# Will this change to a Trainium2 kernel pass its check?

The kernel runs 3 model parts in a row (whispe, codegen350, persimmon) on the 8 cores of one Trainium2 chip. It is written with Tile and Bass and kept as a source tree under src/, which a build step joins into one file. The check builds it, runs it in the instruction-level simulator with the race detector on, and compares the outputs with a reference. The source before the change passes.

## The change

~~~diff
--- a/src/codegen350/tables.py
+++ b/src/codegen350/tables.py
@@ -1,10 +1,13 @@
 from src.codegen350.config import AUG0
 from src.common.kit import BF
+from src.common.stream import landed
+from src.whispe.config import load
 def widen(K):
     S, m = K.sem, K.mem
     K.pool.wait_ge(S.aug, AUG0)
-    for x, raw in enumerate((m.rcos, m.rsin)):
+    for x, (raw, name) in enumerate(((m.rcos, "rcos"), (m.rsin, "rsin"))):
         K.pool.memset(m.wide[:, x], 1.0 - x).then_inc(S.t2, 1)
+        K.pool.wait_ge(*landed(K, load(name)))
         K.pool.wait_ge(S.t2, x + 1)
         for h in range(2):
             for e in range(2):
@@ -12,9 +15,9 @@
     ins.then_inc(S.t2, 1)
 def turn(K):
     S, m = K.sem, K.mem
-    out = m.bank(7).bitcast(BF)
+    out = m.bank(5).bitcast(BF)
     K.pe.wait_ge(S.t2, 3)
-    K.pe.wait_ge(S.mq, 3)
+    K.pe.wait_ge(S.ex, 18)
     for x in range(2):
         for i in range(4):
             at = 512 * x + 128 * i
--- a/src/common/arena.py
+++ b/src/common/arena.py
@@ -14,7 +14,7 @@
     ("wq1", [128, 8, 128], BF), ("wk1", [128, 8, 128], BF), ("wv1", [128, 8, 128], BF),
     ("bv1", [1, 128], BF), ("bo1", [1, 1024], BF),
 )
-A2, _ = lay(BASE, ("tmp3", [128, 2, 1024], BF))
+A2, _ = lay(BASE, ("tmp3", [128, 2, 1024], BF), ("wide", [128, 2, 4, 128], BF))
 A3, END_A3 = lay(BASE, ("wd3", [128, 8, 2048], BF))
 B, END_B = lay(END_A, ("wo1", [128, 8, 1024], BF), ("wu1", [128, 8, 512], BF), ("wd1", [128, 4, 1024], BF))
 B2, END_B2 = lay(
@@ -48,7 +48,6 @@
     ("y", [128, 5, 256], BF), ("y3", [128, 4, 128], BF),
 )
 E1, _ = lay(E["mixg"][2], ("bcol", [128, 16, 32], BF), ("bup3", [128, 8], F32))
-E0, _ = lay(E["pe"][2], ("wide", [128, 2, 4, 128], BF))
 PRELUDE = ("s16", "s32", "veca")
 assert A3["wd3"][2] + 6 * 4096 <= A["wq1"][2]
 assert END_A3 <= END_A and END_B2 <= END_B and END_E <= TOP, (END_A3 - END_A, END_B2 - END_B, END_E - TOP)
@@ -57,7 +56,7 @@
         stack.enter_context(nc.sbuf_tensor("arena", [128, TOP - BASE], mybir.dt.uint8))
         self.psum = stack.enter_context(nc.psum_tensor("banks", [128, 8 * 512], F32))
         self.placed = []
-        for plan in (A, A2, A3, B, B2, C, D, E, E0, E1):
+        for plan in (A, A2, A3, B, B2, C, D, E, E1):
             for name, (shape, dtype, at) in plan.items():
                 t = nc.alloc_sbuf_tensor_at(name, shape, dtype, offset=at)
                 setattr(self, name, t)
--- a/src/common/consts.py
+++ b/src/common/consts.py
@@ -44,8 +44,6 @@
         src = ins[n].rearrange("(r c) -> r c", c=256)
         load(m.vecb[at : at + src.shape[0]], src)
         at += src.shape[0]
-    for t, n in ((m.rcos, "cos"), (m.rsin, "sin")):
-        load(t[:], ins["codegen350_" + n].rearrange("(i p) f -> p i f", p=128))
     load(m.bo1[:], row(w("b_o")))
     load(m.bd12[0:1], row(w("b_down")))
     load(m.bd12[32:33], row(ins["codegen350_b_down"]))
--- a/src/schedule.py
+++ b/src/schedule.py
@@ -52,7 +52,6 @@
     qkv.project_v(K, 2)
     keep(K, 2)
     exchange.hello(K)
-    tables.widen(K)
     K.pe.wait_ge(K.sem.hevv, 4)
     qkv.first_scores(K, 1)
     K.pe.wait_ge(K.sem.qe, 9)
@@ -82,8 +81,6 @@
                 if b == 0:
                     K.pe.wait_ge(K.sem.colv, 1)
                 attention.maxima_row(K, A, b + 1, b + 1, bank=7)
-            if (b, k) == (1, 5):
-                tables.turn(K)
             if (b, k) == (2, 2):
                 oproj.turn(K, 0)
             if (b, k) == (2, 3):
@@ -95,12 +92,14 @@
         if b == 0:
             exchange.wait_hello(K)
         oproj.deal_mix(K, b)
+    tables.widen(K)
 def whispe_ffn(K):
     quadnorm.combine(K, 0)
     oproj.finish(K, 0)
     oproj.turn(K, 1)
     quadnorm.turn(K, 0, 0)
     oproj.project(K, 1)
+    tables.turn(K)
     quadnorm.combine(K, 1)
     oproj.finish(K, 1)
     K.pe.wait_ge(K.sem.tq4, 2)
@@ -249,16 +248,15 @@
     for n in range(4):
         for T in range(2):
             ffn3.down_first(K, n, T)
-            if n and T:
-                out3.add(K, n - 1)
-                if n < 3:
-                    out3.send(K, n - 1)
             if n >= 2 and T:
-                out3.landed_on(K, K.dve, n - 2)
+                out3.add(K, n - 2)
+                out3.send(K, n - 2)
+            if n == 3 and T:
+                out3.landed_on(K, K.dve, 0)
             ffn3.down(K, n, T)
-    out3.send(K, 2)
-    out3.add(K, 3)
-    out3.send(K, 3)
+    for n in (2, 3):
+        out3.add(K, n)
+        out3.send(K, n)
 def landed_rows(K, eng, folds, got):
     for f in folds:
         eng.wait_ge(K.sem.r_y[f], SHARED)
@@ -268,6 +266,7 @@
     K.pool.wait_ge(S.sent, 23 * SENT)
     K.pool.wait_ge(S.sent_p0, 6 * SENT)
     K.pool.wait_ge(S.sent_p1, 4 * SENT)
+    out3.landed_on(K, K.dve, 1)
     out3.landed_on(K, K.dve, 2)
     out3.landed_on(K, K.act, 3)
     K.pool.nop().then_inc(S.fin, 1)
@@ -277,6 +276,7 @@
     stream.stream(K, first.load("wo0"), loads1.loads(K))
     stream.stream(K, second.load("wq"), loads2.loads(K))
     stream.stream(K, third.load("wu0"), loads3.loads(K))
+    K.sp.wait_ge(*quadnorm.arrived(K, 5))
     landed_rows(K, K.sp, (0, 1), K.sem.got0)
 def layers(K):
     S, m = K.sem, K.mem
--- a/src/whispe/config.py
+++ b/src/whispe/config.py
@@ -2,7 +2,7 @@
 NAME = "whispe_"
 BLOCKS, TILES, CHUNKS = 3, 6, 8
 HEADS = Attention(keys=768, causal=False, piece0={0: 0, 1: 6, 2: 12}, score_banks=(0, 2), mix_bank=6)
-LOADS = "x0 x1 wq x2 x3 wk wv x4 x5 wo0 wo1 wo2 wo3 xq0 xq1 xq2 xq3 wu0 wu1 wd0 wd1".split()
+LOADS = "x0 x1 wq x2 x3 wk wv x4 x5 wo0 wo1 wo2 wo3 xq0 xq1 xq2 xq3 wu0 wu1 wd0 wd1 rcos rsin".split()
 def load(name):
     return LOADS.index(name)
 
--- a/src/whispe/ffn.py
+++ b/src/whispe/ffn.py
@@ -21,6 +21,7 @@
     S = K.sem
     K.pe.wait_ge(S.ge, 4 * b + 2)
     if b == 0:
+        K.pe.wait_ge(S.colv, 2)
         K.pe.wait_ge(*landed(K, load("wd0")))
     for n, T in PIECES:
         ffn.down(K, b, n, T, terms(K, b)[:2], stop=False)
--- a/src/whispe/loads.py
+++ b/src/whispe/loads.py
@@ -16,5 +16,6 @@
         *[(m.xq[rows_of(j)], mine[:, :, quarter(j)]) for j in range(4)],
         *[(chunked(m.wu1[:])[:, j : j + 2], wu[:, j : j + 2]) for j in (0, 2)],
         *[(m.wd1[:, k : k + 2], wd[:, k : k + 2]) for k in (0, 2)],
+        *[(t[:], K.ins["codegen350_" + n].rearrange("(i p) f -> p i f", p=128)) for t, n in ((m.rcos, "cos"), (m.rsin, "sin"))],
     ]
 
--- a/src/whispe/oproj.py
+++ b/src/whispe/oproj.py
@@ -13,7 +13,7 @@
     S, m = K.sem, K.mem
     out = quadnorm.chain_bank(K, b).bitcast(BF)[:, 640:896]
     if b == 0:
-        K.pe.wait_ge(S.colv, 2)
+        K.pe.wait_ge(S.mq, 3)
     elif b == 1:
         K.pe.wait_ge(S.mix, 3)
     else:
~~~

## Review

The change moves the tile wide, the rope loads, the bank of tables.turn, and several waits. What order of engine work and stages does src/schedule.py set in its first lines, where tables.widen stands before the change?

~~~text
$ cat -n src/schedule.py | sed -n '1,80p'
1	from src.codegen350 import config as second
2	from src.codegen350 import ffn as ffn2
3	from src.codegen350 import loads as loads2
4	from src.codegen350 import norm as norm2
5	from src.codegen350 import out as out2
6	from src.codegen350 import qkv as qkv2
7	from src.codegen350 import tables
8	from src.common import attention, consts, exchange, quadnorm, stream, vectors
9	from src.common.exchange import SENT, SHARED
10	from src.persimmon import config as third
11	from src.persimmon import ffn as ffn3
12	from src.persimmon import fuse
13	from src.persimmon import loads as loads3
14	from src.persimmon import norm as norm3
15	from src.persimmon import out as out3
16	from src.whispe import config as first
17	from src.whispe import ffn as ffn1
18	from src.whispe import loads as loads1
19	from src.whispe import norm_in, oproj, qkv
20	from src.whispe import out as out1
21	def prelude(K):
22	    consts.vectors(K)
23	    consts.units(K)
24	    consts.masks(K)
25	    consts.first_columns(K)
26	def whispe_heads(K):
27	    A = first.HEADS
28	    K.act.preload_act_table_set("exp_and_others")
29	    consts.warm(K, 44, 6)
30	    stats(K, 0)
31	    for i in (0, 1):
32	        norm_in.normalize(K, i)
33	        norm_in.turn(K, i)
34	    consts.warm(K, 12, 6)
35	    stats(K, 1)
36	    norm_in.gain(K, 0)
37	    for i in (2, 3):
38	        norm_in.normalize(K, i)
39	        norm_in.turn(K, i)
40	    stats(K, 2)
41	    qkv.project(K, 0)
42	    norm_in.gain(K, 1)
43	    keep(K, 0)
44	    for i in (4, 5):
45	        norm_in.normalize(K, i)
46	        norm_in.turn(K, i)
47	    qkv.project(K, 1)
48	    norm_in.gain(K, 2)
49	    keep(K, 1)
50	    qkv.project_qk(K, 2)
51	    qkv.first_scores(K, 0)
52	    qkv.project_v(K, 2)
53	    keep(K, 2)
54	    exchange.hello(K)
55	    tables.widen(K)
56	    K.pe.wait_ge(K.sem.hevv, 4)
57	    qkv.first_scores(K, 1)
58	    K.pe.wait_ge(K.sem.qe, 9)
59	    consts.warm(K, 12, 0)
60	    attention.maxima_row(K, A, 0, 0)
61	    attention.score_half(K, A, 1, 1, 0)
62	    vectors.later_vectors(K)
63	    K.pe.wait_ge(K.sem.aug, 12)
64	def stats(K, b):
65	    for i in (2 * b, 2 * b + 1):
66	        norm_in.stats(K, i)
67	def keep(K, b):
68	    for x in range(3):
69	        qkv.keep(K, b, x)
70	def whispe_rounds(K):
71	    A = first.HEADS
72	    ahead = {(0, 1): (1, 1), (0, 4): (2, 0), (1, 1): (2, 1)}
73	    for b in range(3):
74	        for k in range(6):
75	            attention.piece(K, A, b, b, k)
76	            if k >= 2:
77	                attention.values(K, A, b, b, k - 2)
78	            if (b, k) in ahead:
79	                r, T = ahead[b, k]
80	                attention.score_half(K, A, r, r, T)
~~~

These lines showed tables.widen at line 55 after exchange.hello, and whispe_rounds beginning at line 70. What do lines 159 to 238 say about the send/add order ahead of the persimmon stage?

~~~text
$ cat -n src/schedule.py | sed -n '159,238p'
159	    qkv2.rotate(K, 0)
160	    qkv2.turn_values(K, 0)
161	    ffn2.up(K, 0, 0)
162	    ffn2.gelu(K, 0, 0)
163	    for c in (5, 6, 7):
164	        fuse.chunk(K, c)
165	    K.pool.wait_ge(*quadnorm.arrived(K, 4))
166	    deal1(K, 2)
167	    K.pe.wait_ge(K.sem.rq, 2)
168	    K.pe.wait_ge(K.sem.ve, 1)
169	    consts.warm(K, 16, 2)
170	    heads2(K, 1)
171	    out1.send(K, 0)
172	    out1.send(K, 1)
173	    ffn2.up(K, 1, 0)
174	    ffn2.gelu(K, 1, 0)
175	    K.pe.wait_ge(K.sem.rr, 4)
176	    K.pe.wait_ge(K.sem.ve, 2)
177	    attention.score_half(K, A, 3, 1, 0)
178	    ffn2.up(K, 1, 1)
179	    ffn2.gelu(K, 1, 1)
180	    K.act.preload_act_table_set("exp_and_others")
181	    attention.score_half(K, A, 3, 1, 1)
182	    ffn2.up(K, 0, 1, tiles=(0,))
183	    attention.maxima_row(K, A, 3, 1)
184	    ffn2.up(K, 0, 1, tiles=(1,))
185	    qkv2.wait_heads(K)
186	    attention.piece(K, A, 3, 1, 0)
187	    attention.piece(K, A, 3, 1, 1)
188	    K.pe.wait_ge(K.sem.ge, 18)
189	    K.pe.wait_ge(K.sem.hs, 5)
190	    attention.score_half(K, A, 4, 0, 0, banks=(0, 6))
191	    attention.piece(K, A, 3, 1, 2)
192	    attention.values(K, A, 3, 1, 0)
193	    attention.piece(K, A, 3, 1, 3)
194	    attention.values(K, A, 3, 1, 1)
195	    attention.score_half(K, A, 4, 0, 1, banks=(0, 6))
196	    attention.values(K, A, 3, 1, 2)
197	    attention.values(K, A, 3, 1, 3)
198	    ffn2.mixed(K, 1)
199	    attention.maxima_row(K, A, 4, 0, bank=0)
200	    out1.add(K, 2)
201	    ffn2.down_first(K, 1)
202	    attention.piece(K, A, 4, 0, 0)
203	    attention.piece(K, A, 4, 0, 1)
204	    ffn2.turn_mix(K, 1)
205	    pieces2(K, 1)
206	    K.pool.wait_ge(K.sem.r_p[3][1], exchange.HERE)
207	    out1.send(K, 2)
208	    attention.values(K, A, 4, 0, 0)
209	    attention.values(K, A, 4, 0, 1)
210	    ffn2.mixed(K, 0)
211	    ffn2.gelu(K, 0, 1)
212	    ffn2.down_first(K, 0)
213	    ffn2.turn_mix(K, 0)
214	    out2.add(K, 1)
215	    norm3.read(K)
216	    for T in range(2):
217	        ffn2.down(K, 0, 0, T)
218	    quadnorm.combine(K, 5)
219	    norm3.finish(K)
220	    ffn2.down(K, 0, 1, 0)
221	    quadnorm.turn(K, 5, 2)
222	    ffn2.down(K, 0, 1, 1)
223	    for n in range(2):
224	        ffn2.deal(K, 0, n)
225	    out2.send(K, 1)
226	def heads2(K, b):
227	    qkv2.project(K, b)
228	    qkv2.take(K, b)
229	    qkv2.rotate(K, b)
230	    qkv2.turn_values(K, b)
231	def pieces2(K, b):
232	    for n in range(2):
233	        for T in range(2):
234	            ffn2.down(K, b, n, T)
235	        ffn2.deal(K, b, n)
236	def persimmon(K):
237	    fuse.bias_rows(K)
238	    fuse.bias_sum(K)
~~~

The rest of the persimmon stage is still open. What do lines 238 to the end of src/schedule.py set for sends, the tail waits and the stream order?

~~~text
$ cat -n src/schedule.py | sed -n '238,317p'
238	    fuse.bias_sum(K)
239	    for m in range(8):
240	        ffn3.up(K, m)
241	        if m % 2:
242	            ffn3.relu(K, m - 1)
243	            ffn3.relu(K, m)
244	        if m == 2:
245	            out2.add(K, 0)
246	            out2.send(K, 0)
247	    landed_rows(K, K.pool, (2,), K.sem.got0b)
248	    landed_rows(K, K.pool, (3, 4), K.sem.got1)
249	    for n in range(4):
250	        for T in range(2):
251	            ffn3.down_first(K, n, T)
252	            if n and T:
253	                out3.add(K, n - 1)
254	                if n < 3:
255	                    out3.send(K, n - 1)
256	            if n >= 2 and T:
257	                out3.landed_on(K, K.dve, n - 2)
258	            ffn3.down(K, n, T)
259	    out3.send(K, 2)
260	    out3.add(K, 3)
261	    out3.send(K, 3)
262	def landed_rows(K, eng, folds, got):
263	    for f in folds:
264	        eng.wait_ge(K.sem.r_y[f], SHARED)
265	    eng.nop().then_inc(got, 1)
266	def finish(K):
267	    S = K.sem
268	    K.pool.wait_ge(S.sent, 23 * SENT)
269	    K.pool.wait_ge(S.sent_p0, 6 * SENT)
270	    K.pool.wait_ge(S.sent_p1, 4 * SENT)
271	    out3.landed_on(K, K.dve, 2)
272	    out3.landed_on(K, K.act, 3)
273	    K.pool.nop().then_inc(S.fin, 1)
274	    K.act.nop().then_inc(S.fin, 1)
275	def weights(K):
276	    stream.stream(K, 0, loads1.first_loads(K))
277	    stream.stream(K, first.load("wo0"), loads1.loads(K))
278	    stream.stream(K, second.load("wq"), loads2.loads(K))
279	    stream.stream(K, third.load("wu0"), loads3.loads(K))
280	    landed_rows(K, K.sp, (0, 1), K.sem.got0)
281	def layers(K):
282	    S, m = K.sem, K.mem
283	    prelude(K)
284	    done = {(S.got0, 1): [K.y0[:, :]], (S.got0b, 1): [K.y0b[:, :]], (S.got1, 1): [K.y1[:, :]], **{(S.got2[n], 1): [K.y2[n][:, :]] for n in range(4)}, (S.fin, 2): [*(t[:] for t in m.placed), m.psum[:]]}
285	    with K.tc.tile_critical(name="layers", done=done):
286	        weights(K)
287	        whispe_heads(K)
288	        whispe_rounds(K)
289	        whispe_ffn(K)
290	        codegen(K)
291	        persimmon(K)
292	        finish(K)
293	    K.sp.dma_start(out=K.outs[0][0:512, :], in_=K.y0[:, :])
294	    K.sp.dma_start(out=K.outs[0][512:768, :], in_=K.y0b[:, :])
295	    K.sp.dma_start(out=K.outs[1][:, :], in_=K.y1[:, :])
296	    for n in range(4):
297	        K.sp.dma_start(out=K.outs[2][:, 512 * n : 512 * n + 512], in_=K.y2[n][:, :])
~~~

Line 272 runs landed_on on act, and lines 276 to 280 put all streams on one helper before landed_rows. Which reads and writes of wide and the bank are in tables.widen and tables.turn?

~~~text
$ cat -n src/codegen350/tables.py | sed -n '1,50p'
1	from src.codegen350.config import AUG0
2	from src.common.kit import BF
3	def widen(K):
4	    S, m = K.sem, K.mem
5	    K.pool.wait_ge(S.aug, AUG0)
6	    for x, raw in enumerate((m.rcos, m.rsin)):
7	        K.pool.memset(m.wide[:, x], 1.0 - x).then_inc(S.t2, 1)
8	        K.pool.wait_ge(S.t2, x + 1)
9	        for h in range(2):
10	            for e in range(2):
11	                ins = K.pool.tensor_copy(out=m.wide[:, x, :, 64 * h + e : 64 * h + 32 : 2], in_=raw[:])
12	    ins.then_inc(S.t2, 1)
13	def turn(K):
14	    S, m = K.sem, K.mem
15	    out = m.bank(7).bitcast(BF)
16	    K.pe.wait_ge(S.t2, 3)
17	    K.pe.wait_ge(S.mq, 3)
18	    for x in range(2):
19	        for i in range(4):
20	            at = 512 * x + 128 * i
21	            ins = K.pe.transpose(out[:, at : at + 128], m.wide[:, x, i, :], m.ident[:])
22	    ins.then_inc(S.tab, 1)
23	    K.dve.wait_ge(S.tab, 1)
24	    for x, table in enumerate((m.cos, m.sin)):
25	        ins = K.dve.tensor_copy(out=table[:], in_=out[:, 512 * x : 512 * x + 512])
26	    ins.then_inc(S.colv, 1)
~~~

The role of tables.py is to widen and turn the rope tables. Where does src/common/arena.py place wide, rcos, rsin, tmp3 and their neighbours?

~~~text
$ cat -n src/common/arena.py | sed -n '1,80p'
1	from math import prod
2	from concourse import mybir
3	from src.common.kit import BF, F32
4	BASE, TOP = 16512, 229344
5	def lay(at, *rows):
6	    plan = {}
7	    for name, shape, dtype in rows:
8	        plan[name] = (shape, dtype, at)
9	        at += (prod(shape[1:]) * (4 if dtype == F32 else 2) + 31) // 32 * 32
10	    return plan, at
11	A, END_A = lay(
12	    BASE,
13	    ("x", [128, 6, 1024], BF), ("h1", [128, 8, 768], BF),
14	    ("wq1", [128, 8, 128], BF), ("wk1", [128, 8, 128], BF), ("wv1", [128, 8, 128], BF),
15	    ("bv1", [1, 128], BF), ("bo1", [1, 1024], BF),
16	)
17	A2, _ = lay(BASE, ("tmp3", [128, 2, 1024], BF))
18	A3, END_A3 = lay(BASE, ("wd3", [128, 8, 2048], BF))
19	B, END_B = lay(END_A, ("wo1", [128, 8, 1024], BF), ("wu1", [128, 8, 512], BF), ("wd1", [128, 4, 1024], BF))
20	B2, END_B2 = lay(
21	    END_A,
22	    ("w3", [128, 8, 1024], BF),
23	    ("turn_q", [128, 2, 256], BF), ("turn_1", [128, 2, 256], F32), ("turn_2", [128, 2, 256], F32), ("turn_v", [128, 256], BF),
24	    ("relu3", [128, 4, 256], F32), ("bd3", [1, 2048], BF), ("brow", [128, 1024], BF),
25	)
26	C, END_C = lay(
27	    END_B,
28	    ("wq2", [128, 8, 128], BF), ("wk2", [128, 8, 128], BF), ("wv2", [128, 8, 128], BF),
29	    ("wo2", [128, 1024], BF), ("wu2", [128, 8, 512], BF), ("wd2", [128, 4, 1024], BF),
30	)
31	D, END_D = lay(END_C, ("wu3", [128, 16, 1024], BF))
32	E, END_E = lay(
33	    END_D,
34	    ("ident", [128, 128], BF), ("ones", [128, 128], BF), ("sel", [128, 2, 32], BF),
35	    ("quad", [128, 4, 32], F32), ("mask_qk", [128, 128], BF), ("mask_kq", [128, 128], BF),
36	    ("swap", [128, 128], BF), ("s16", [128, 16], F32), ("s32", [128, 32], F32), ("half", [128, 1], F32),
37	    ("veca", [9, 256], BF), ("vecb", [24, 256], BF), ("cola", [128, 4, 9], F32), ("colb", [128, 4, 24], F32),
38	    ("bd12", [33, 1024], BF),
39	    ("vecq", [128, 256], BF), ("spread", [128, 128], BF), ("tableq", [128, 4, 256], BF),
40	    ("cos", [128, 512], BF), ("sin", [128, 512], BF), ("rcos", [128, 4, 16], BF), ("rsin", [128, 4, 16], BF),
41	    ("stat1", [128, 6, 2, 6], F32), ("mv1", [128, 6, 2], F32), ("rstd1", [128, 6], F32),
42	    ("qn", [128, 768], BF), ("kn", [128, 768], BF), ("qa", [128, 2, 768], BF), ("ka", [128, 2, 768], BF), ("v", [128, 6, 2, 65], BF),
43	    ("mcol", [128, 2, 4], BF), ("mpart", [128, 2, 2], BF), ("pT", [128, 4, 2, 256], BF), ("rsum", [128, 4], F32),
44	    ("mix", [128, 5, 2, 128], BF), ("mixT", [128, 2, 256], BF), ("mixg", [32, 3, 8, 128], BF), ("mixgT", [128, 2, 8, 32], BF), ("xq", [128, 3, 256], BF), ("z", [128, 3, 256], F32),
45	    ("stat", [128, 6, 6], F32), ("mv", [128, 6, 2], F32), ("var", [128, 6], F32), ("rstd", [128, 6], F32),
46	    ("cent", [128, 2, 256], F32), ("hq", [128, 2, 256], BF), ("hT", [128, 6, 256], BF),
47	    ("every", [128, 3, 8, 256], BF), ("hid", [128, 2, 4, 256], BF), ("part", [128, 2, 2, 1024], BF), ("pe", [128, 3, 2, 1024], BF),
48	    ("y", [128, 5, 256], BF), ("y3", [128, 4, 128], BF),
49	)
50	E1, _ = lay(E["mixg"][2], ("bcol", [128, 16, 32], BF), ("bup3", [128, 8], F32))
51	E0, _ = lay(E["pe"][2], ("wide", [128, 2, 4, 128], BF))
52	PRELUDE = ("s16", "s32", "veca")
53	assert A3["wd3"][2] + 6 * 4096 <= A["wq1"][2]
54	assert END_A3 <= END_A and END_B2 <= END_B and END_E <= TOP, (END_A3 - END_A, END_B2 - END_B, END_E - TOP)
55	class Arena:
56	    def __init__(self, nc, stack):
57	        stack.enter_context(nc.sbuf_tensor("arena", [128, TOP - BASE], mybir.dt.uint8))
58	        self.psum = stack.enter_context(nc.psum_tensor("banks", [128, 8 * 512], F32))
59	        self.placed = []
60	        for plan in (A, A2, A3, B, B2, C, D, E, E0, E1):
61	            for name, (shape, dtype, at) in plan.items():
62	                t = nc.alloc_sbuf_tensor_at(name, shape, dtype, offset=at)
63	                setattr(self, name, t)
64	                if name not in PRELUDE:
65	                    self.placed.append(t)
66	    def bank(self, i, n=1):
67	        return self.psum[:, 512 * i : 512 * (i + n)]
~~~

Line 51 puts wide at pe's own offset, over the first bytes of pe; the new A2 row puts it at 16512 + 4096 = 20608, which is tile 2 of x (16512 + 2 x 2048) and the start of wd3 chunk 1 (16512 + 4096). Which gates do the persimmon loads wait on before they write wd3?

~~~text
$ cat -n src/persimmon/loads.py | sed -n '1,40p'
1	from src.common.exchange import HERE
2	from src.common.kit import row
3	FREE = 10
4	BEHIND = (("r_mix0", 3), ("r_mix1", 3), ("r_h4", 16))
5	def loads(K):
6	    S, m, w = K.sem, K.mem, lambda n: K.ins["persimmon_" + n]
7	    wu = w("w_up").rearrange("(f j p u) n -> p (f j) u n", f=2, j=4, u=2)
8	    wd = w("w_down").rearrange("(k p) n -> p k n", p=128)
9	    out = [
10	        *[(m.wu3[:, c], wu[:, c // 2, c % 2]) for low in range(8) for c in (low, low + 8)],
11	        *[
12	            (m.wd3[:, k, cols], wd[:, k, cols], (S.fu, 8) if k < 6 else (S.zp, 3))
13	            for k in range(8) for cols in (slice(0, 1024), slice(1024, 2048))
14	        ],
15	        (m.bd3[:], row(w("b_down")), (S.dn, 12)),
16	    ]
17	    at = FREE
18	    for name, count in BEHIND:
19	        out[at] = (*out[at], (getattr(S, name), HERE))
20	        at += count
21	    return out
~~~

wd3 is gated by fu >= 8 for k < 6. Which banks do attention.score_half, maxima_row, piece and values use, and what does ex >= 18 cover?

~~~text
$ cat -n src/common/attention.py | sed -n '1,80p'
1	from dataclasses import dataclass
2	from src.common.kit import ACT, ALU, AX, BF, block, heads
3	SCALE = 0.125
4	@dataclass(frozen=True)
5	class Attention:
6	    keys: int
7	    causal: bool
8	    piece0: dict
9	    score_banks: tuple
10	    mix_bank: int
11	    def chunks(self, b):
12	        return min(2 * b + 2, self.keys // 128) if self.causal else self.keys // 128
13	    def first(self, b, k):
14	        return max(0, 128 * k - 256 * b) if self.causal else 0
15	def score_half(K, A, r, b, T, banks=None, after=None):
16	    S, m, banks = K.sem, K.mem, banks or A.score_banks
17	    q0 = 256 * b + 128 * T
18	    top = q0 + 128 if A.causal else A.keys
19	    out = [m.bank(banks[h], 2 if A.keys > 512 else 1) for h in range(2)]
20	    K.pe.wait_ge(S.mx, 4 * r + 2 * T if after is None else after)
21	    spans = [(k, min(top, k + 512)) for k in range(0, top, 512)]
22	    for k0, k1 in spans:
23	        for h in range(2):
24	            last = not A.causal and k1 == top
25	            ins = K.pe.matmul(out[h][:, k0:k1], lhsT=m.qn[heads(h), q0 : q0 + 128], rhs=m.kn[heads(h), k0:k1], start=True, stop=not A.causal or k1 < top)
26	            if last:
27	                ins.then_inc(S.sc, 1)
28	    if A.causal:
29	        for h in range(2):
30	            K.pe.matmul(out[h][:, q0:top], lhsT=m.ident[:], rhs=m.mask_qk[:], start=False, stop=True).then_inc(S.sc, 1)
31	    K.dve.wait_ge(S.sc, 4 * r + 2 * T - 2)
32	    width = 1024 if A.keys > 512 else 512
33	    step = (banks[1] - banks[0]) * 512 // width
34	    first = banks[0] * 512 // width
35	    both = m.psum[:].rearrange("q (x k) -> q x k", k=width)[:, first : first + step + 1 : step, 0:top]
36	    K.dve.tensor_reduce(out=m.mcol[:, r % 2, T::2], in_=both, axis=AX.X, op=ALU.max, negate=True).then_inc(S.mx, 2)
37	def maxima_row(K, A, r, b, bank=None):
38	    S, m, n = K.sem, K.mem, A.piece0[r]
39	    out = m.bank(4 + n % 2 if bank is None else bank).bitcast(BF)[64:65, 0:512]
40	    K.pe.wait_ge(S.mx, 4 * r + 4)
41	    if n >= 2 and bank is None:
42	        K.pe.wait_ge(S.ex, n - 1)
43	    for i in range(4):
44	        ins = K.pe.transpose(out[:, 128 * i : 128 * i + 128], m.mcol[:, r % 2, i : i + 1], m.ident[:])
45	    ins.then_inc(S.mr, 1)
46	    K.act.wait_ge(S.mr, r + 1)
47	    K.act.copy(out=m.qa[64:65, :, block(b)], in_=out.rearrange("o (h q) -> o h q", h=2)).then_inc(S.mq, 1)
48	def piece(K, A, r, b, k):
49	    S, m, n, f = K.sem, K.mem, A.piece0[r] + k, A.first(b, k)
50	    bank = m.bank(4 + n % 2)
51	    if k == 0:
52	        K.pe.wait_ge(S.mq, r + 1)
53	    if n >= 2:
54	        K.pe.wait_ge(S.ex, n - 1)
55	    diagonal = A.causal and 128 * k >= 256 * b
56	    K.pe.matmul(bank[:, 0:256], lhsT=m.ident[:], rhs=m.qn[:, 0:256], start=True, stop=True)
57	    for h in range(2):
58	        at = 256 * h + f
59	        ins = K.pe.matmul(bank[:, at : 256 * h + 256], lhsT=m.ka[:, h, 128 * k : 128 * k + 128], rhs=m.qa[:, h, 256 * b + f : 256 * b + 256], start=True, stop=not diagonal)
60	        if diagonal:
61	            ins = K.pe.matmul(bank[:, at : at + 128], lhsT=m.ident[:], rhs=m.mask_kq[:], start=False, stop=True)
62	    ins.then_inc(S.s2, 1)
63	    K.act.wait_ge(S.s2, n + 1)
64	    if n >= 4:
65	        K.act.wait_ge(S.av, n - 3)
66	    both = bank.rearrange("k (h q) -> k h q", h=2)
67	    K.act.activation(out=m.pT[:, n % 4, :, f:256], in_=both[:, :, f:256], func=ACT.Exp, scale=SCALE).then_inc(S.ex, 1)
68	def values(K, A, r, b, k):
69	    S, m, n = K.sem, K.mem, A.piece0[r] + k
70	    bank = m.bank(A.mix_bank)
71	    K.pe.wait_ge(S.ex, n + 1)
72	    if k == 0 and r:
73	        K.pe.wait_ge(S.mix, r)
74	        if r == 4:
75	            K.pe.wait_ge(S.mg, 4)
76	    for T in range(2):
77	        if A.causal and 128 * k >= 256 * b + 128 * (T + 1):
78	            continue
79	        for h in range(2):
80	            ins = K.pe.matmul(
~~~

Hazards named so far: bank 5 reuse, wd3 bytes under wide at 20608. In the whispe feed-forward, where a colv wait is added, down_first calls ffn.down. Which banks do ffn.up, ffn.down and keep in src/common/ffn.py use, with which waits?

~~~text
$ cat -n src/common/ffn.py | sed -n '1,60p'
1	from src.common.exchange import deal_rows
2	from src.common.kit import ACT, halves_first
3	def slot_of(K, t):
4	    return K.mem.bank(t % 4 // 2)[:, 256 * (t % 2) : 256 * (t % 2) + 256]
5	def up(K, t, m, weight, chunks, rhs):
6	    S = K.sem
7	    if t >= 4 and t % 2 == 0:
8	        K.pe.wait_ge(S.ge, t - 2)
9	    for c in range(chunks):
10	        ins = K.pe.matmul(slot_of(K, t), lhsT=weight[:, c, 128 * m : 128 * m + 128], rhs=rhs(c), start=c == 0, stop=c == chunks - 1)
11	    ins.then_inc(S.up, 1)
12	def gelu(K, t, bias, hid):
13	    K.act.wait_ge(K.sem.up, t + 2 - t % 2)
14	    K.act.activation(out=halves_first(hid), in_=slot_of(K, t), func=ACT.Gelu_apprx_tanh, bias=bias).then_inc(K.sem.ge, 1)
15	def down(K, i, n, T, terms, start=True, stop=True):
16	    S, d = K.sem, 4 * i + 2 * n + T
17	    e = d // 2
18	    if e >= 2 and start:
19	        K.pe.wait_ge((S.ea, S.ev)[T], e - 1)
20	    for k, (l, r) in enumerate(terms):
21	        ins = K.pe.matmul(
22	            K.mem.bank(2 + d % 4), lhsT=l[:, 128 * T : 128 * T + 128], rhs=r[:, 512 * n : 512 * n + 512],
23	            start=start and k == 0, stop=stop and k == len(terms) - 1,
24	        )
25	    if stop:
26	        ins.then_inc(S.dn, 1)
27	def keep(K, i, n, T, dst, sent=()):
28	    S, d = K.sem, 4 * i + 2 * n + T
29	    eng = (K.act, K.dve)[T]
30	    for gate in sent:
31	        eng.wait_ge(*gate)
32	    eng.wait_ge(S.dn, d + 1)
33	    (K.act.copy if T == 0 else K.dve.tensor_copy)(out=dst, in_=K.mem.bank(2 + d % 4)).then_inc((S.ea, S.ev)[T], 1)
34	def deal(K, i, n, dst, src, arrival, sent):
35	    S, e = K.sem, 2 * i + n
36	    K.pool.wait_ge(S.ea, e + 1)
37	    K.pool.wait_ge(S.ev, e + 1)
38	    deal_rows(K, dst, src, arrival, sent)
~~~

The landing hazard is still open. Where do persimmon down_first, down and landing write, and which counts gate them?

~~~text
$ cat -n src/persimmon/ffn.py | sed -n '1,70p'
1	from src.common import ffn, quadnorm
2	from src.common.exchange import deal_rows
3	from src.common.kit import ACT, ALU, halves_first
4	from src.common.stream import landed
5	from src.persimmon.config import BLOCK, CHUNKS, TILE0, load
6	def hid(K):
7	    return K.mem.hid[:].rearrange("p b m t -> p (b m) t")
8	def up(K, m):
9	    if m == 0:
10	        K.pe.wait_ge(K.sem.fu, CHUNKS)
11	        K.pe.wait_ge(*quadnorm.arrived(K, 5))
12	    ffn.up(K, TILE0 + m, m, K.mem.w3, CHUNKS, lambda c: quadnorm.gathered(K, 2, c))
13	def relu(K, m):
14	    S, mem, t = K.sem, K.mem, TILE0 + m
15	    K.act.wait_ge(S.up, t + 2 - t % 2)
16	    if m == 0:
17	        K.act.wait_ge(S.bu, 1)
18	    if m >= 4:
19	        K.act.wait_ge(S.sq, m - 3)
20	    r = mem.relu3[:, m % 4, :]
21	    K.act.activation(out=r, in_=ffn.slot_of(K, t), func=ACT.Relu, bias=mem.bup3[:, m : m + 1]).then_inc(S.ge, 1)
22	    K.dve.wait_ge(S.ge, t + 1)
23	    if m == 0:
24	        K.dve.wait_ge(S.dn, 20)
25	    split = r.rearrange("q (s T p) -> q s T p", T=2, s=8)
26	    K.dve.tensor_tensor(out=halves_first(hid(K)[:, m, :]), in0=split, in1=split, op=ALU.mult).then_inc(S.sq, 1)
27	def down_first(K, n, T):
28	    if (n, T) == (0, 0):
29	        K.pe.wait_ge(K.sem.sq, 4)
30	        for k in range(4):
31	            for half in range(2):
32	                K.pe.wait_ge(*landed(K, load(f"wd{k}{half}")))
33	    ffn.down(K, BLOCK, n, T, terms(K)[:4], stop=False)
34	def terms(K):
35	    return [(hid(K)[:, k, :], K.mem.wd3[:, k, :]) for k in range(8)]
36	def down(K, n, T):
37	    S, mem = K.sem, K.mem
38	    if (n, T) == (0, 0):
39	        K.pe.wait_ge(S.sq, 8)
40	        for k in range(4, 8):
41	            for half in range(2):
42	                K.pe.wait_ge(*landed(K, load(f"wd{k}{half}")))
43	    ffn.down(K, BLOCK, n, T, terms(K)[4:], start=False)
44	    part = mem.part[:].rearrange("p T a c -> p T (a c)")
45	    sent = [(S.sent_p0, 96), (S.sent_p1, 64)] if n == 0 else []
46	    cols = slice(512 * n, 512 * n + 512)
47	    ffn.keep(K, BLOCK, n, T, part[:, T, cols], sent)
48	    if T == 1:
49	        K.pool.wait_ge(S.ea, 2 * BLOCK + n + 1)
50	        K.pool.wait_ge(S.ev, 2 * BLOCK + n + 1)
51	        deal_rows(K, landing(K, n), part[:, :, cols], S.r_l[n], S.sent)
52	def landing(K, n):
53	    return K.mem.pe[:, 1:3].rearrange("q s T c -> q (s T c)").rearrange("q (n T c) -> q n T c", n=4, T=2)[:, n]
~~~

The wd3 loads over wide wait for fu. Where does fuse.py increment fu?

~~~text
$ cat -n src/persimmon/fuse.py | sed -n '1,60p'
1	from src.common.kit import ACT, ALU
2	from src.common.stream import landed
3	from src.persimmon.config import load
4	GAIN, BIAS, UP = 8, 16, 4
5	def chunk(K, c):
6	    S, m = K.sem, K.mem
7	    j, u = divmod(c, 2)
8	    K.act.wait_ge(*landed(K, load(f"wu{8 + c}")))
9	    if c >= 2:
10	        K.act.wait_ge(S.fu, c - 1)
11	    tmp = m.tmp3[:, c % 2, :]
12	    K.act.activation(out=tmp, in_=m.wu3[:, 8 + c, :], func=ACT.Copy, scale=m.colb[:, u, GAIN + 4 + j : GAIN + 5 + j]).then_inc(S.fa, 1)
13	    K.dve.wait_ge(*landed(K, load(f"wu{c}")))
14	    if c == 0:
15	        K.dve.wait_ge(S.zp, 3)
16	    K.dve.wait_ge(S.fa, c + 1)
17	    g0 = m.colb[:, u, GAIN + j : GAIN + j + 1]
18	    K.dve.scalar_tensor_tensor(out=m.w3[:, c, :], in0=m.wu3[:, c, :], scalar=g0, in1=tmp, op0=ALU.mult, op1=ALU.add).then_inc(S.fu, 1)
19	def columns(K):
20	    m = K.mem
21	    src = m.colb[:, 0:2, BIAS : BIAS + 8].rearrange("p u r -> p r u").unsqueeze(3).broadcast_to([128, 8, 2, 32])
22	    K.dve.tensor_copy(out=m.bcol[:].rearrange("p (r u) x -> p r u x", u=2), in_=src).then_inc(K.sem.bc, 1)
23	def bias_rows(K):
24	    S, m = K.sem, K.mem
25	    K.pe.wait_ge(S.bc, 1)
26	    K.pe.wait_ge(S.mq, 5)
27	    K.pe.wait_ge(S.ge, 20)
28	    for n in range(2):
29	        for s in range(4):
30	            for g in range(4):
31	                c = 4 * s + g
32	                ins = K.pe.matmul(
33	                    m.bank(n)[32 * g : 32 * g + 32], lhsT=m.bcol[:, c, :], rhs=m.wu3[:, c, 512 * n : 512 * n + 512], start=s == 0, stop=s == 3
34	                )
35	        ins.then_inc(S.br, 1)
36	    for n in range(2):
37	        K.act.wait_ge(S.br, n + 1)
38	        K.act.copy(out=m.brow[:, 512 * n : 512 * n + 512], in_=m.bank(n)).then_inc(S.be, 1)
39	def bias_sum(K):
40	    S, m, out = K.sem, K.mem, K.mem.bank(7)[:, 0:8]
41	    K.pe.wait_ge(S.be, 2)
42	    for t in range(8):
43	        ins = K.pe.matmul(out[:, t : t + 1], lhsT=m.brow[:, 128 * t : 128 * t + 128], rhs=m.ones[:, 0:1], start=True, stop=True)
44	    ins.then_inc(S.bs, 1)
45	    K.dve.wait_ge(S.bs, 1)
46	    up = m.colb[:, 2:4, UP : UP + 4].rearrange("p v r -> p r v")
47	    K.dve.scalar_tensor_tensor(
48	        out=m.bup3[:].rearrange("p (r v) -> p r v", v=2), in0=out.rearrange("p (r v) -> p r v", v=2), scalar=1.0 / 32, in1=up, op0=ALU.mult, op1=ALU.add
49	    ).then_inc(S.bu, 1)
~~~

fuse.py line 18 puts fu on dve, behind the tab wait of the same engine; deal(1) no longer follows send(0) on pool, and landing in lines 52 and 53 is pe slots 1 and 2. Which pe slots do out2.add(0) and add(1) read?

~~~text
$ cat -n src/codegen350/out.py | sed -n '1,50p'
1	from src.codegen350.config import ROUND
2	from src.common import fold
3	from src.common.kit import block
4	def add(K, b):
5	    f = ROUND[b]
6	    fold.fold(K, f, b, 32)
7	    fold.output_rows(K, f, K.mem.y[:, b, :])
8	def send(K, b):
9	    fold.send_rows(K, ROUND[b], K.y1[block(b), :])
~~~

out2 passes b as the third argument of fold.fold. How does fold choose slot, bank and waits, and does out2.add(0) read pe slot 0?

~~~text
$ cat -n src/common/fold.py | sed -n '1,50p'
1	from src.common.exchange import HERE, place_rows
2	from src.common.kit import ALU, quarter, rows_of
3	def fold(K, f, slot, at):
4	    S, m, out = K.sem, K.mem, K.mem.bank(6)[:, 0:256]
5	    if f:
6	        K.pe.wait_ge(S.yq, f)
7	        K.pe.wait_ge(S.hs, f + 3 if f < 3 else f + 2)
8	    for j in range(4):
9	        K.pe.matmul(out[rows_of(j)], lhsT=m.ones[at : at + 1, 0:32], rhs=m.bd12[at : at + 1, quarter(j)], start=True, stop=False)
10	    for n in range(2):
11	        K.pe.wait_ge(S.r_p[f][n], HERE)
12	        for T in range(2):
13	            for j in (2 * n, 2 * n + 1):
14	                t = K.pe.matmul(out[rows_of(j)], lhsT=m.sel[:, T, :], rhs=m.pe[:, slot, T, quarter(j)], start=False, stop=T == 1)
15	    t.then_inc(S.fo, 1)
16	def output_rows(K, f, residual):
17	    S, m = K.sem, K.mem
18	    K.dve.wait_ge(S.fo, f + 1)
19	    K.dve.tensor_tensor(out=m.y[:, f, :], in0=m.bank(6)[:, 0:256], in1=residual, op=ALU.add).then_inc(S.yq, 1)
20	def send_rows(K, f, dst):
21	    K.pool.wait_ge(K.sem.yq, f + 1)
22	    place_rows(K, dst, K.mem.y[:, f, :], K.sem.r_y[f])
~~~

fold.py line 14 reads pe at its slot argument, so out2.add(0) reads slot 0. No hazard was found that fires. Does the check pass on the changed kernel?

## Verdict

1. The change moves wide to 20608, the rope loads to the ring, tables.turn to bank 5, out3.add and out3.send later.
2. wide lies on wd3 chunk 1. wd3 loads wait fu 8, incremented by dve (fuse.py 18) behind its tab wait, so the transposes are done.
3. Rope reads were ordered by the prelude; now pool waits landed.
4. Bank 5: ex 18 covers the last Exp. The next writer is ffn.down, bank 2 + d % 4; down_first waits colv 2.
5. Weighing most: deal(1) no longer follows send(0). landing is pe slots 1 and 2; out2.add(0), after arrived(K, 5), reads slot 0. Slots 1 and 2 are read on PE before quadnorm.turn(5), and ffn3.up waits for arrived(K, 5). The landing hazard is closed.
6. Line 268 awaits a total. sp's wait for arrived(K, 5) follows every load.

Forecast: passes.

## The check

~~~text
tile_stack_whispe_codegen350_persimmon.py: 33 modules, 1408 lines
Relative error of output 0 in the simulator: 3.332e-03
Relative error of output 1 in the simulator: 4.742e-03
Relative error of output 2 in the simulator: 5.692e-03
1 passed
~~~

## What the pass rests on

The check passed, so no hazard fired. The wait on colv in down_first has a second cover: quadnorm.turn(1, 1) on PE waits hq 2 from dve behind the table copies. The landed wait in widen has no such cover in printed lines. Where does lib/concourse describe how RaceCondition treats a dma write and an engine read?

~~~text
$ grep -rnE 'RaceCondition|race_detect|race detector|happens.before|vector clock' lib/concourse
(library or docs, not printed)
~~~

Does src/codegen350/tables.py now hold one landed line in the loop?

~~~text
$ cat -n src/codegen350/tables.py | sed -n '1,29p'
1	from src.codegen350.config import AUG0
2	from src.common.kit import BF
3	from src.common.stream import landed
4	from src.whispe.config import load
5	def widen(K):
6	    S, m = K.sem, K.mem
7	    K.pool.wait_ge(S.aug, AUG0)
8	    for x, (raw, name) in enumerate(((m.rcos, "rcos"), (m.rsin, "rsin"))):
9	        K.pool.memset(m.wide[:, x], 1.0 - x).then_inc(S.t2, 1)
10	        K.pool.wait_ge(*landed(K, load(name)))
11	        K.pool.wait_ge(S.t2, x + 1)
12	        for h in range(2):
13	            for e in range(2):
14	                ins = K.pool.tensor_copy(out=m.wide[:, x, :, 64 * h + e : 64 * h + 32 : 2], in_=raw[:])
15	    ins.then_inc(S.t2, 1)
16	def turn(K):
17	    S, m = K.sem, K.mem
18	    out = m.bank(5).bitcast(BF)
19	    K.pe.wait_ge(S.t2, 3)
20	    K.pe.wait_ge(S.ex, 18)
21	    for x in range(2):
22	        for i in range(4):
23	            at = 512 * x + 128 * i
24	            ins = K.pe.transpose(out[:, at : at + 128], m.wide[:, x, i, :], m.ident[:])
25	    ins.then_inc(S.tab, 1)
26	    K.dve.wait_ge(S.tab, 1)
27	    for x, table in enumerate((m.cos, m.sin)):
28	        ins = K.dve.tensor_copy(out=table[:], in_=out[:, 512 * x : 512 * x + 512])
29	    ins.then_inc(S.colv, 1)
~~~

The lib search pointed to race_detector.pyi lines 41, 42 and 141, and its printed lines did not show how a dma write against an engine read is treated. tables.py line 10 is the one landed wait in the loop. Does the check fail once that line alone is taken away?

Line 10 of src/codegen350/tables.py makes pool wait until the ring loads of rcos and rsin have landed before line 14 copies them into wide. The change moved these loads from the prelude in consts.vectors to the end of the whispe loads on sp, so the order set by the prelude is gone. In the lines read, nothing else carries an arrival of loads 21 and 22 to pool before widen. Without the wait the DMA writes and the pool reads are unordered, and the race detector should likely report a data race even where the bytes arrive early enough.

~~~diff
--- a/src/codegen350/tables.py
+++ b/src/codegen350/tables.py
@@ -7,7 +7,6 @@
     K.pool.wait_ge(S.aug, AUG0)
     for x, (raw, name) in enumerate(((m.rcos, "rcos"), (m.rsin, "rsin"))):
         K.pool.memset(m.wide[:, x], 1.0 - x).then_inc(S.t2, 1)
-        K.pool.wait_ge(*landed(K, load(name)))
         K.pool.wait_ge(S.t2, x + 1)
         for h in range(2):
             for e in range(2):
~~~

The build should pass; the run likely stops with RaceCondition between the sp load of rcos and the pool tensor_copy in widen, line 14 of tables.py before the edit.

~~~text
tile_stack_whispe_codegen350_persimmon.py: 33 modules, 1407 lines
E   concourse.bass_interp.WorkerRaceCondition: Worker process crashed during simulation: 1 (exit code 1), 2 (exit code 1), 3 (exit code 1), 4 (exit code 1), 5 (exit code 1), 6 (exit code 1), 7 (exit code 1), 8 (exit code 1)
E   Worker 1 raised bass_rust.RaceCondition: Single-core race (core 0)
E   READ(timed_kernel/rcos_142) without proper synchronization with prior op WRITE(timed_kernel/rcos_142) that updates ring5 to 48, but this READ only waited on ring5 >= 32. The prior op is SDMA packets on HWDGE queue of SP (qSPDynamicHW) engines 0,1,2,3,4,5,6,7,8,9,10,11,12,13,14,15 (#21 on engine 0).
E   Prior Instruction I-269 :  SP DMACopy wait:S[ring5]>=32 out=[dt.bfloat16@timed_kernel/rcos_142_set:[[64, 128], [16, 4], [1, 16]]] in=[dt.bfloat16@codegen350_cos_set:[[16, 128], [2048, 4], [1, 16]]] queue=qSPDynamicHW mode=Copy oob_is_err=True cce_op=AluOpType.bypass single_packet=False ant_dge_precooked=True  update:S[ring5]+=16 layer=timed_kernel
E   Current Instruction I-1172 :  PL TensorCopy wait:S[t2]>=1 out=[dt.bfloat16@timed_kernel/wide_102_set:[[1024, 128], [128, 4], [2, 16]]] in=[dt.bfloat16@timed_kernel/rcos_142_set:[[64, 128], [1, 64]]]  layer=timed_kernel
E   Prior WRITE AP: PhysicalAccessPattern(ap=[[64, 128], [16, 4], [1, 16]], offset=0, dtype=dt.bfloat16, dynamic_ap_info=None, memref='timed_kernel/rcos_142', memsetref='timed_kernel/rcos_142_set', shape_register=None, bass_ap=None)
E   Current READ AP: PhysicalAccessPattern(ap=[[64, 128], [1, 64]], offset=0, dtype=dt.bfloat16, dynamic_ap_info=None, memref='timed_kernel/rcos_142', memsetref='timed_kernel/rcos_142_set', shape_register=None, bass_ap=None)
E   Shadow view of prior WRITE:350
E   Shadow view of current READ:699
E   Prior Instruction Traceback:
E     File "test_sim_stack_whispe_codegen350_persimmon.py", line 1161, in test_tile_stack_whispe_codegen350_persimmon
E       _rtest()
E     File "test_sim_stack_whispe_codegen350_persimmon.py", line 867, in test_tile_stack_whispe_codegen350_persimmon
E       _ret = tile_stack_whispe_codegen350_persimmon_kernel(tc, ins, outs)
E     File "src/main.py:24, in tile_stack_whispe_codegen350_persimmon_kernel
E       schedule__layers(K)
E     File "src/schedule.py:286, in schedule__layers
E       schedule__weights(K)
E     File "src/schedule.py:276, in schedule__weights
E       common_stream__stream(K, whispe_config__load("wo0"), whispe_loads__loads(K))
E     File "src/common/stream.py:11, in common_stream__stream
E       K.sp.dma_start(out=dst, in_=src).then_inc(ring[k % common_sems__RING], 16)
E   Current Instruction Traceback:
E     File "test_sim_stack_whispe_codegen350_persimmon.py", line 1161, in test_tile_stack_whispe_codegen350_persimmon
E       _rtest()
E     File "test_sim_stack_whispe_codegen350_persimmon.py", line 867, in test_tile_stack_whispe_codegen350_persimmon
E       _ret = tile_stack_whispe_codegen350_persimmon_kernel(tc, ins, outs)
E     File "src/main.py:24, in tile_stack_whispe_codegen350_persimmon_kernel
E       schedule__layers(K)
E     File "src/schedule.py:288, in schedule__layers
E       schedule__whispe_rounds(K)
E     File "src/schedule.py:95, in schedule__whispe_rounds
E       codegen350_tables__widen(K)
E     File "src/codegen350/tables.py:13, in codegen350_tables__widen
E       ins = K.pool.tensor_copy(out=m.wide[:, x, :, 64 * h + e : 64 * h + 32 : 2], in_=raw[:])
E   caused by RuntimeError: in instruction I-1172: OpDebugInfo(OpDebugInfoData { op_name: None, tensorizer_id: None, filename: Some("tile_stack_whispe_codegen350_persimmon.py"), lineno: Some(563), bass_funcname: Some("codegen350_tables__widen"), kernel_name: Some("test_tile_stack_whispe_codegen350_persimmon:timed_kernel"), 
E   (The other workers' errors are in this exception's `raised`, and on stderr.)
1 failed
~~~

## Why

The change moves the loads of rcos and rsin from src/common/consts.py to the end of the whispe loads, which sp issues on ring semaphores. In src/codegen350/tables.py, widen now waits on landed for each table before pool copies it into wide. The changed kernel passed. With that line removed, all eight workers crashed, and worker 1 reported RaceCondition: the rcos load updates ring5 to 48, while the pool read had only waited on ring5 >= 32. The runs do not isolate the rsin wait, the new place of wide, bank 5, or the later out3.add and out3.send.

In these runs, pool's copy of ring-loaded rcos held behind its landed wait and failed without it; the earlier source, with rcos loaded in src/common/consts.py, passed without that wait.

Read before the verdict: src/schedule.py:1-80, src/schedule.py:159-238, src/schedule.py:238-317, src/codegen350/tables.py:1-50, src/common/arena.py:1-80, src/persimmon/loads.py:1-40, src/common/attention.py:1-80, src/common/ffn.py:1-60, src/persimmon/ffn.py:1-70, src/persimmon/fuse.py:1-60, src/codegen350/out.py:1-50, src/common/fold.py:1-50.
